# Will this change to a Trainium2 kernel pass its check?

The kernel runs 3 model parts in a row (tinystar, lstm, stablelm) on the 8 cores of one Trainium2 chip. It is written with Tile and Bass and kept as a source tree under src/, which a build step joins into one file. The check builds it, runs it in the instruction-level simulator with the race detector on, and compares the outputs with a reference. The source before the change passes.

## The change

~~~diff
--- a/src/common/exchange.py
+++ b/src/common/exchange.py
@@ -1,9 +1,9 @@
-from src.common.types import GROUP
+from concourse import mybir
+from concourse.libnrt import PhysicalAddress, logical_to_physical_core_id
+from concourse.replica_groups import get_dma_mask_from_physical
+from src.common.types import CORES, GROUP
 def gather(tc, out, mine, pattern, sizes=None, stream=None):
-    with tc.collective(replica_groups=GROUP, shared_outs=[out], sems=1, stream=stream) as cc:
-        (recv,) = cc.sems
-        inc = cc.remote_dma_broadcast_einops(out, mine, remote_sem=recv, repeat=pattern, sizes=sizes)
-        return cc.wait_inc(recv, inc, acquire=[out])
+    return gather_parts(tc, [(out, mine)], pattern, sizes, stream)[0]
 def gather_parts(tc, parts, pattern, sizes=None, stream=None):
     outs = [out for out, _ in parts]
     with tc.collective(replica_groups=GROUP, shared_outs=outs, sems=len(parts), stream=stream) as cc:
@@ -11,4 +11,24 @@
         for recv, (out, mine) in zip(cc.sems, parts):
             sent.append((recv, cc.remote_dma_broadcast_einops(out, mine, remote_sem=recv, repeat=pattern, sizes=sizes), out))
         return [cc.wait_inc(recv, inc, acquire=[out]) for recv, inc, out in sent]
+def route_to_first(arm):
+    rank = arm.logical % CORES
+    phys = logical_to_physical_core_id(arm.logical - rank, arm.node_id_4)
+    first = PhysicalAddress.from_phys(phys, arm.node_id_4)
+    return rank, first.pnc, first.rid, get_dma_mask_from_physical(arm.pa.phys, first.phys)
+def send_to_first(core, out, slot, mine, stream):
+    tc = core.tc
+    with tc.collective(replica_groups=GROUP, shared_outs=[out], sems=1, stream=stream) as cc:
+        (recv,) = cc.sems
+        total = {}
+        for arm in tc.SwitchCoreId([mybir.EngineType.Pool], n=128):
+            rank, pid, routing_id, mask = route_to_first(arm)
+            total.setdefault(arm.logical - rank, {})[rank] = bin(mask).count("1")
+            cc.remote_dma(slot(rank), mine, remote_sem=recv, pid=pid, routing_id=routing_id, dma_engine_mask=mask)
+        (arrived,) = {sum(engines.values()) for engines in total.values()}
+        for arm in tc.SwitchCoreId([mybir.EngineType.Pool], n=128):
+            if arm.logical % CORES == 0:
+                cc.wait_inc(recv, arrived, acquire=[out])
+def store_on_first(core, engine, out, source):
+    engine.dma_start(out=out, in_=source, cond=core.pid < 1)
 
--- a/src/tinystar/handover.py
+++ b/src/tinystar/handover.py
@@ -1,4 +1,4 @@
-from src.common.exchange import gather, gather_parts
+from src.common.exchange import gather_parts, send_to_first, store_on_first
 from src.common.types import BF16, P
 from src.tinystar.config import KT, TOKENS, WIDTH
 FIRST = 32
@@ -26,6 +26,7 @@
     return [out for out, _ in parts]
 def store_output(core, y0, out):
     rows = core.arena.tile("outputs", [P, 8, WIDTH], BF16, name="y0_all")
-    gather(core.tc, rows[:], y0[:], "R m d -> S m R d", stream="outputs")
-    core.nc.sync.dma_start(out=out[:, :].rearrange("(m c) d -> m (c d)", c=8), in_=rows[:].rearrange("m c d -> m (c d)"))
+    send_to_first(core, rows[:], lambda rank: rows[:, rank, :], y0[:], "outputs")
+    target = out[:, :].rearrange("(m c) d -> m (c d)", c=8)
+    store_on_first(core, core.nc.sync, target, rows[:].rearrange("m c d -> m (c d)"))
 
~~~

## Review

The diff replaces a broadcast gather of y0_all with sends to the first core and a conditional store. Which lines of src/ use gather, gather_parts, store_output, the stream named outputs, or SwitchCoreId, and does any other place use a one-core send like send_to_first?

~~~text
$ grep -rnE 'gather\(|gather_parts|store_output|"outputs"|SwitchCoreId|remote_dma|cond=|wait_inc|y0' src
src/tinystar/handover.py:1:from src.common.exchange import gather, gather_parts
src/tinystar/handover.py:7:    y0 = core.arena.tile("y0", [P, WIDTH], BF16, name="y0")
src/tinystar/handover.py:8:    core.nc.vector.tensor_copy(y0[:], x[:])
src/tinystar/handover.py:9:    return y0
src/tinystar/handover.py:10:def send_input(core, y0):
src/tinystar/handover.py:13:    banks = [arena.bank("narrow", [P, KT, TOKENS], BF16, turn=0, name="y0t_bank")]
src/tinystar/handover.py:15:        core.nc.tensor.transpose(banks[0][:, k, :], y0[:, k * P : (k + 1) * P], core_eye[:])
src/tinystar/handover.py:18:        packed = arena.tile("y0t", [P, KT, hi - lo], BF16, at=at, name=f"y0t{i}")
src/tinystar/handover.py:24:    marks = gather_parts(core.tc, flat, "R p f -> S p R f")
src/tinystar/handover.py:27:def store_output(core, y0, out):
src/tinystar/handover.py:28:    rows = core.arena.tile("outputs", [P, 8, WIDTH], BF16, name="y0_all")
src/tinystar/handover.py:29:    gather(core.tc, rows[:], y0[:], "R m d -> S m R d", stream="outputs")
src/tinystar/project.py:27:    mark = gather(core.tc, every[:], mine[:], "R (j m) f -> S (R m) j f", sizes={"m": 16})
src/schedule.py:42:        y0 = handover.round_output(core, x)
src/schedule.py:43:        xt = handover.send_input(core, y0)
src/schedule.py:49:        store_input = lambda: handover.store_output(core, y0, outs[0])
src/common/plan.py:52:_share("y0t", "hid")
src/common/plan.py:59:    ("outputs", 12288),
src/common/plan.py:67:_share("y0", "sx")
src/common/exchange.py:2:def gather(tc, out, mine, pattern, sizes=None, stream=None):
src/common/exchange.py:5:        inc = cc.remote_dma_broadcast_einops(out, mine, remote_sem=recv, repeat=pattern, sizes=sizes)
src/common/exchange.py:6:        return cc.wait_inc(recv, inc, acquire=[out])
src/common/exchange.py:7:def gather_parts(tc, parts, pattern, sizes=None, stream=None):
src/common/exchange.py:12:            sent.append((recv, cc.remote_dma_broadcast_einops(out, mine, remote_sem=recv, repeat=pattern, sizes=sizes), out))
src/common/exchange.py:13:        return [cc.wait_inc(recv, inc, acquire=[out]) for recv, inc, out in sent]
src/lstm/step.py:48:    mark = gather(core.tc, state[:], mine[:], "R p f -> S p R f", stream="state")
src/lstm/output.py:30:    gather(core.tc, rows[:], mine[:], "R (c j) u -> S (j c) R u", sizes={"c": 8}, stream="rows")
src/lstm/output.py:35:    rows = core.arena.tile("outputs", [SEQS, 8, n, P], BF16, name="y1_late")
src/lstm/output.py:38:    gather(core.tc, flat, mine, "R (c j) f -> S (j c) R f", sizes={"c": 8}, stream="outputs")
src/stablelm/output.py:14:    gather(core.tc, every[:].rearrange("p r i b -> p r (i b)"), flat, "R p f -> S p R f", stream="rows")
src/stablelm/output.py:21:    gather(core.tc, rows[:], mine[:], "R p f -> S p R f", stream="rows")
~~~

The grep listed lstm/output.py:35-38 as a second user of the arena name and the stream outputs, and no present one-core send in src. What does src/lstm/output.py do with that tile after the gather on every core, and where does it store?

~~~text
$ cat -n src/lstm/output.py | sed -n '1,50p'
1	from concourse import bass
2	from src.common.exchange import gather
3	from src.common.types import BF16, F32, P
4	from src.lstm.config import KT, SEQS, STEPS
5	EARLY = 2
6	def own_inputs(core, xt):
7	    mine = core.arena.tile("x_mine", [P, STEPS, SEQS], BF16, name="x_mine")
8	    at = first = 0
9	    for part in xt:
10	        n = part.shape[-1] // 12
11	        raw = core.arena.tile("x_raw", [P, 8, 12 * n], BF16, at=at, name=f"x_raw{first}")
12	        core.nc.scalar.dma_start(out=raw[:], in_=part[:, :, bass.ds(core.pid % 6, 1), :].squeeze(2))
13	        for t in range(n):
14	            out = mine[:, first + t, :].rearrange("p (c j) -> p c j", c=8)
15	            core.nc.gpsimd.tensor_copy(out, raw[:, :, 12 * t : 12 * (t + 1)])
16	        at, first = at + 192 * n, first + n
17	    return mine
18	def project_rows(core, t, x_mine, state, w_o, out):
19	    nc = core.nc
20	    bank = core.arena.bank("rows", [SEQS, P], F32, name=f"y1_{t}_bank")
21	    nc.tensor.matmul(bank[:], x_mine[:, t, :], core.consts.eye[:], start=True, stop=False)
22	    nc.tensor.matmul(bank[:], core.consts.ones[0:1, 0:SEQS], core.rows_late.at("lstm_b_o", 0, P), start=False, stop=False)
23	    for k in range(KT):
24	        nc.tensor.matmul(bank[:], state[:, k, :], w_o[:, k, :], start=False, stop=k == KT - 1)
25	    nc.vector.tensor_copy(out, bank[:])
26	def early_rows(core, t, x_mine, state, w_o, out):
27	    mine = core.arena.tile("y1_mine", [SEQS, P], BF16, at=256 * t, name=f"y1_mine{t}")
28	    project_rows(core, t, x_mine, state, w_o, mine[:])
29	    rows = core.arena.tile("y1", [SEQS, 8, P], BF16, at=2048 * t, name=f"y1_{t}")
30	    gather(core.tc, rows[:], mine[:], "R (c j) u -> S (j c) R u", sizes={"c": 8}, stream="rows")
31	    core.nc.sync.dma_start(out=out[SEQS * t : SEQS * (t + 1), :], in_=rows[:].rearrange("s r u -> s (r u)"))
32	    return rows
33	def late_rows(core, mine, out):
34	    n = STEPS - EARLY
35	    rows = core.arena.tile("outputs", [SEQS, 8, n, P], BF16, name="y1_late")
36	    flat = rows[:].rearrange("s r t u -> s r (t u)")
37	    mine = mine[:].rearrange("s t u -> s (t u)")
38	    gather(core.tc, flat, mine, "R (c j) f -> S (j c) R f", sizes={"c": 8}, stream="outputs")
39	    for t in range(n):
40	        step = out[SEQS * (EARLY + t) : SEQS * (EARLY + t + 1), :].rearrange("s (r u) -> s r u", u=P)
41	        core.nc.sync.dma_start(out=step, in_=rows[:, :, t, :])
~~~

Lines 35-38 show that y1_late takes the arena name outputs and the stream outputs that y0_all takes, so remote writes of y1_late may meet the y0_all store. Where in the library are collective, shared_outs, stream, remote_dma and wait_inc defined?

~~~text
$ grep -rnE 'def collective|shared_outs|def remote_dma|def wait_inc|def SwitchCoreId|stream:|stream=' lib/concourse
(library or docs, not printed)
~~~

The list was cut off; it pointed to integration.py and quad_alltoall.py, not to the class that TileContext.collective returns. Where does lib/concourse/tile.py define collective, remote_dma, wait_inc, SwitchCoreId and the handling of shared_outs?

~~~text
$ grep -rnE 'tile[a-z_]*\.pyi?|(def (collective|remote_dma\w*|wait_inc|SwitchCoreId|switch_core_id|_?handshake\w*|_?enter\w*)\(|shared_outs( and|\)|:| =| is| must|`)|class \w*Collective\w*)' lib/concourse/tile.py
(library or docs, not printed)
~~~

The grep pointed to lib/concourse/tile.py, with the collective context at 603, shared_outs at 692, remote_dma at 1108 and collective at 2266. What does the context's description promise on peers' readiness when a tile's bytes are handed to another collective on the same stream?

~~~text
$ cat -n lib/concourse/tile.py | sed -n '603,682p'
(library or docs, not printed)
~~~

The same grep pointed to tile.py 2266 for collective and 2329 for shared_outs. How do shared_outs and stream decide the barrier or handshake between cores, and which later writes does it order?

~~~text
$ cat -n lib/concourse/tile.py | sed -n '2335,2414p'
(library or docs, not printed)
~~~

Tile.py 2363-2364 asks for alternate_barrier_sems when the transfers of a body leave some cores of a group untied to others; send_to_first omits it. Hazards: early barrier counts, peer-specific receive counts, y1_late bytes over the y0_all store, and outs left unwritten elsewhere. In schedule.py, found by the first grep, what runs between store_output and late_rows, and on which outs?

~~~text
$ cat -n src/schedule.py | sed -n '1,75p'
1	from contextlib import ExitStack
2	from concourse import mybir
3	from src.common.core import Core
4	from src.common.stream import Stream
5	from src.common.vectors import Columns, Rows
6	from src.loads import bulk
7	from src.lstm import layer as lstm
8	from src.lstm import state as lstm_state
9	from src.lstm import weights as lstm_weights
10	from src.stablelm import layer as stablelm
11	from src.stablelm import weights as stablelm_weights
12	from src.stablelm.cache import Keys
13	from src.tinystar import handover
14	from src.tinystar import layer as tinystar
15	from src.tinystar import weights as tinystar_weights
16	BY_HAND = {mybir.EngineType.PE, mybir.EngineType.Activation, mybir.EngineType.DVE}
17	BUDGET = (4, 4, 5, 6, 6, 6, 6, 6)
18	def run(tc, ins, outs):
19	    with ExitStack() as stack:
20	        core = Core(stack, tc)
21	        stack.enter_context(tc.manual_schedule(engines=BY_HAND))
22	        x = tinystar.load_tokens(core, ins)
23	        core.stream = Stream(core, bulk(core, ins))
24	        core.stream.start("q0")
25	        core.load_consts()
26	        core.consts.load("eye")
27	        core.gains = Columns(core, "gains", tinystar_weights.gain_vectors(ins, ("g_a", "b_a")), core.nc.scalar)
28	        core.consts.cast("eye")
29	        core.gains.cast()
30	        core.rows = Rows(core, "rows", tinystar_weights.row_vectors(ins, ("b_k", "b_v", "b_q")), core.nc.scalar)
31	        core.consts.load("step", "spread", "split")
32	        loaded = []
33	        def load_rest():
34	            late = tinystar_weights.gain_vectors(ins, ("g_m", "b_m")) + tinystar_weights.hidden_bias(ins)
35	            core.gains_late = Columns(core, "gains_late", late + stablelm_weights.gain_vectors(ins), core.nc.sync)
36	            core.rows_tiny = Rows(core, "rows_tiny", tinystar_weights.row_vectors(ins, ("b_o", "b_down")), core.nc.sync)
37	            late = lstm_weights.row_vectors(ins, core.pid) + stablelm_weights.row_vectors(ins)
38	            core.rows_late = Rows(core, "rows_late", late, core.nc.sync)
39	            loaded.extend(lstm_state.load_state(core, ins))
40	        keys = Keys(core, "turn_keys")
41	        x = tinystar.run(core, x, load_rest, keys.turn_groups)
42	        y0 = handover.round_output(core, x)
43	        xt = handover.send_input(core, y0)
44	        keys.turn_groups(2)
45	        keys.role = "late"
46	        core.spare.add(keys.task())
47	        def start_stablelm(first, second):
48	            core.spare.add(stablelm.task(core, keys, ins, first, second, outs[2]))
49	        store_input = lambda: handover.store_output(core, y0, outs[0])
50	        lstm.run(core, loaded, xt, outs[1], start_stablelm, store_input, lambda t: BUDGET[t])
51	        core.spare.finish()
~~~

Schedule.py lines 48-50 pass store_output to lstm.run as store_input with outs[0]; they do not show what runs in between or where outs lie. Where does lstm call store_input and late_rows, and where are outs, core.pid and CORES set in src?

~~~text
$ grep -rnE 'store_input|late_rows|early_rows|step\.\w+\(|for t in|outs|\.pid\b|partition_id|CORES|GROUP|"y1_mine"|TileContext|advance|shared_hbm|addr_space|Shared|num_cores|_share\(|kind=' src
src/main.py:18:def tile_stack_tinystar_lstm_stablelm_kernel(tc, ins, outs):
src/main.py:19:    run(tc, ins, outs)
src/tinystar/layer.py:10:    core.nc.sync.dma_start(out=raw[:], in_=rows[bass.ds(core.pid, 1), :, :].squeeze(0))
src/tinystar/attend.py:65:        for t in range(1 if j == 2 * b + 1 else 0, TILES):
src/tinystar/attend.py:79:        for t in range(TILES):
src/tinystar/attend.py:90:        for t in range(TILES):
src/schedule.py:18:def run(tc, ins, outs):
src/schedule.py:37:            late = lstm_weights.row_vectors(ins, core.pid) + stablelm_weights.row_vectors(ins)
src/schedule.py:48:            core.spare.add(stablelm.task(core, keys, ins, first, second, outs[2]))
src/schedule.py:49:        store_input = lambda: handover.store_output(core, y0, outs[0])
src/schedule.py:50:        lstm.run(core, loaded, xt, outs[1], start_stablelm, store_input, lambda t: BUDGET[t])
src/common/core.py:9:        self.pid = tc.nc.partition_id()
src/common/consts.py:3:from src.common.types import BF16, CORES, F32, P
src/common/consts.py:12:            ("step", step[bass.ds(core.pid, 1), :, :].squeeze(0)),
src/common/consts.py:37:    c, mu = np.arange(CORES)[:, None, None], np.arange(16)[None, :, None]
src/common/consts.py:38:    key = (8 * np.arange(16)[None, :] + np.arange(CORES)[:, None]).reshape(1, 1, P)
src/common/consts.py:40:    return np.concatenate([table, np.full((CORES, 1, P), BIG)], axis=1).astype(np.float32)
src/common/plan.py:13:def _share(name, owner):
src/common/plan.py:49:_share("const_raw", "hid")
src/common/plan.py:50:_share("kv", "mixed")
src/common/plan.py:51:_share("x_first", "mix")
src/common/plan.py:52:_share("y0t", "hid")
src/common/plan.py:57:    ("y1_mine", 2048),
src/common/plan.py:67:_share("y0", "sx")
src/common/plan.py:68:_share("x_raw", "query_blocks")
src/common/plan.py:69:_share("y2_mine", "v_new")
src/common/plan.py:70:_share("smix", "spread_max")
src/common/exchange.py:1:from src.common.types import GROUP
src/common/exchange.py:3:    with tc.collective(replica_groups=GROUP, shared_outs=[out], sems=1, stream=stream) as cc:
src/common/exchange.py:8:    outs = [out for out, _ in parts]
src/common/exchange.py:9:    with tc.collective(replica_groups=GROUP, shared_outs=outs, sems=len(parts), stream=stream) as cc:
src/common/types.py:8:CORES = 8
src/common/types.py:9:GROUP = [list(range(CORES))]
src/lstm/output.py:12:        core.nc.scalar.dma_start(out=raw[:], in_=part[:, :, bass.ds(core.pid % 6, 1), :].squeeze(2))
src/lstm/output.py:13:        for t in range(n):
src/lstm/output.py:26:def early_rows(core, t, x_mine, state, w_o, out):
src/lstm/output.py:27:    mine = core.arena.tile("y1_mine", [SEQS, P], BF16, at=256 * t, name=f"y1_mine{t}")
src/lstm/output.py:33:def late_rows(core, mine, out):
src/lstm/output.py:39:    for t in range(n):
src/lstm/layer.py:3:from src.lstm.output import EARLY, early_rows, late_rows, own_inputs, project_rows
(61 lines in all)
~~~

The cut list showed CORES = 8, GROUP as one group of eight, core.pid as tc.nc.partition_id, and lstm/layer.py as importer of late_rows; it did not show the callers. What do the lines of src/lstm/layer.py place between store_input and late_rows, and does another collective tie the cores there?

~~~text
$ cat -n src/lstm/layer.py | sed -n '1,60p'
1	from src.common.types import BF16, P
2	from src.lstm.config import SEQS, STEPS
3	from src.lstm.output import EARLY, early_rows, late_rows, own_inputs, project_rows
4	from src.lstm.state import turn_state
5	from src.lstm.step import Gates, share_state
6	def run(core, loaded, xt, out, on_rows, store_input, budget):
7	    state, cell = turn_state(core, *loaded)
8	    stream = core.stream
9	    w_in, w_back, w_o = stream.get("w_in"), stream.get("w_back"), stream.get("lstm_o")
10	    x_mine = own_inputs(core, xt)
11	    late = core.arena.tile("y1_mine", [SEQS, STEPS - EARLY, P], BF16, at=512, name="y1_mine_late")
12	    gates = Gates(core, 0)
13	    gates.drive(xt, w_in)
14	    early, before = [], None
15	    for t in range(STEPS):
16	        gates.recur(state, w_back)
17	        cell, mine = gates.close(cell)
18	        before, state = state, share_state(core, t, mine)
19	        if t + 1 < STEPS:
20	            gates = Gates(core, t + 1)
21	            gates.drive(xt, w_in)
22	        if 0 < t <= EARLY:
23	            early.append(early_rows(core, t - 1, x_mine, before, w_o, out))
24	        elif t > EARLY:
25	            project_rows(core, t - 1, x_mine, before, w_o, late[:, t - 1 - EARLY, :])
26	        if t == EARLY:
27	            on_rows(*early)
28	        core.spare.fill(budget(t))
29	        if t == EARLY:
30	            store_input()
31	    project_rows(core, STEPS - 1, x_mine, state, w_o, late[:, STEPS - 1 - EARLY, :])
32	    late_rows(core, late, out)
~~~

Layer.py 15-32 place store_input at t == EARLY, then the remaining share_state steps, then late_rows; whether Pool's order keeps y1_late's signal behind those steps is open. Tile.py 727 was listed for wait_inc: is an arrival announced in one SwitchCoreId arm counted per core, so later signals on other cores do not wait?

~~~text
$ cat -n lib/concourse/tile.py | sed -n '727,806p'
(library or docs, not printed)
~~~

Tile.py 756-759 answer that arms may announce different totals and the join pads the others, so cores 1-7 wait for no y0 arrival. By tile.py 611-615 a ready signal waits, among others, until its own slots hold the arrivals declared on them up to then, settled ones aside. How many slots has the ring, and has a ready signal high priority?

~~~text
$ grep -rnE 'collective_slots\(|(COLLECTIVE|RING|SLOT)[A-Z_]*(SLOT|SEM|SIZE|RING)[A-Z_]* *[:=]|ring of (collective|[0-9])|collective_sem\w* *[:=]|num_collective\w*|slots in the ring|HIGH_PRIORITY|alternate_barrier_sems=True' lib/concourse
(library or docs, not printed)
~~~

Still open: where Pool places y1_late's ready signal, and whether outs on cores 1-7 are compared. The missing tie between y0_all's barrier and y1_late's barrier weighs most. Does the changed kernel end in a semaphore race?

## Verdict

1. The change replaces y0_all's eight-way broadcast by sends to core 0; the wait on recv stands in core 0's arm, and the store has cond core.pid < 1.
2. Receive count: tile.py 756-759 lets arms announce different totals and pads the others at the join, so cores 1-7 do not block. Closed for deadlock.
3. Bytes: y1_late takes the arena name outputs (output.py 35). Its ready signal carries the shared APs (tile.py 2353-2355), so core 0's store likely holds it back; this presumes a sound barrier.
4. Barrier count: output.py 38 uses stream outputs too, hence the same barrier semaphores (tile.py 618-620). Before, each core's next signal waited for its own y0 arrivals from all eight cores. Now cores 1-7 receive nothing and skip the store, so one may signal for y1_late while a slow peer still waits in y0's barrier; that signal can stand in for a missing one. Tile.py 2363-2364 asks for alternate_barrier_sems where the transfers leave some cores of a group untied to others; send_to_first omits it.
5. The share_state turns after store_input (layer.py 15-30) would likely order the signals if Pool kept y1_late's signal behind one of their barriers. It has high priority, the ring has 8 slots by default (tile.py 1478), and no line read shows such an order. Open, and likely fires.
6. Also open: outs[0] is unwritten on cores 1-7 if each is compared. Weighed lower.
Result: semaphore race.

Forecast: semaphore race.

## The check

~~~text
tile_stack_tinystar_lstm_stablelm.py: 36 modules, 1305 lines
E   concourse.bass_interp.WorkerRaceCondition: Worker process crashed during simulation: 1 (exit code 1), 2 (exit code 1), 5 (exit code 1), 6 (exit code 1), 7 (exit code 1), 8 (exit code 1)
E   Worker 1 raised bass_rust.SemaphoreRace: core 3 (I-3997) increments semaphore 252:monotonic_252 from 16 to 18 and is ordered neither after Pool (I-2543)'s wait for it >= 16 nor after core 4 (I-2536) (incremented it to 2), core 7 (I-2536) (incremented it to 4), core 1 (I-2536) (incremented it to 6), core 2 (I-2536) (incremented it to 8), core 5 (I-2536) (incremented it to 10), core 3 (I-2536) (incremented it to 12), core 6 (I-2536) (incremented it to 14), core 0 (I-2536) (incremented it to 16), which that wait counted: on hardware it may land first and be what that wait saw instead.
E   (The other workers' errors are in this exception's `raised`, and on stderr.)
1 failed
~~~

## Finding the cause

The check answered yes: core 3's I-3997 raises semaphore 252 from 16 to 18, unordered after Pool's I-2543 wait for 16. Tile.py 2363-2364 names alternate_barrier_sems for a body whose transfers leave some cores of a group untied to others. Which lines of tile.py make the barrier key and token depend on that flag?

~~~text
$ grep -rnE 'alternate_barrier_sems|def _barrier_keys|def _collective_token|_turn' lib/concourse/tile.py
(library or docs, not printed)
~~~

Lines 1854-1863 and 1873-1898 of tile.py build the barrier keys, and line 1998 speaks of a stream used with and without alternate_barrier_sems. May send_to_first carry the flag on the stream outputs while y1_late's gather does not, and what do 1990-2000 say in that case?

~~~text
$ cat -n lib/concourse/tile.py | sed -n '1975,2032p'
(library or docs, not printed)
~~~

The same grep pointed to tile.py 1854-1920 for the key. How does the key of a collective with the flag differ from that of one without it, for a named stream, and which of the two sets does each use take?

~~~text
$ cat -n lib/concourse/tile.py | sed -n '1852,1930p'
(library or docs, not printed)
~~~

The first grep over src/ had listed two uses of the stream outputs, in handover.py and in lstm/output.py; the changed handover.py passes the name by position. Which lines of src/ name the streams now, after the change?

~~~text
$ grep -rnE 'stream="|"outputs"|send_to_first|stream=stream' src
src/tinystar/handover.py:1:from src.common.exchange import gather_parts, send_to_first, store_on_first
src/tinystar/handover.py:28:    rows = core.arena.tile("outputs", [P, 8, WIDTH], BF16, name="y0_all")
src/tinystar/handover.py:29:    send_to_first(core, rows[:], lambda rank: rows[:, rank, :], y0[:], "outputs")
src/common/plan.py:59:    ("outputs", 12288),
src/common/exchange.py:9:    with tc.collective(replica_groups=GROUP, shared_outs=outs, sems=len(parts), stream=stream) as cc:
src/common/exchange.py:19:def send_to_first(core, out, slot, mine, stream):
src/common/exchange.py:21:    with tc.collective(replica_groups=GROUP, shared_outs=[out], sems=1, stream=stream) as cc:
src/lstm/step.py:48:    mark = gather(core.tc, state[:], mine[:], "R p f -> S p R f", stream="state")
src/lstm/output.py:30:    gather(core.tc, rows[:], mine[:], "R (c j) u -> S (j c) R u", sizes={"c": 8}, stream="rows")
src/lstm/output.py:35:    rows = core.arena.tile("outputs", [SEQS, 8, n, P], BF16, name="y1_late")
src/lstm/output.py:38:    gather(core.tc, flat, mine, "R (c j) f -> S (j c) R f", sizes={"c": 8}, stream="outputs")
src/stablelm/output.py:14:    gather(core.tc, every[:].rearrange("p r i b -> p r (i b)"), flat, "R p f -> S p R f", stream="rows")
src/stablelm/output.py:21:    gather(core.tc, rows[:], mine[:], "R p f -> S p R f", stream="rows")
~~~

Tile.py 1861-1863 give a flagged collective a key of its own, 1892 gives that key two sets, and 1993-1995 leave mixed use of a stream accepted while no entry is asked for. The grep shows outputs shared by handover.py 29 and output.py 38. Does the flag on send_to_first's collective remove the race?

The message names barrier semaphore 252: the eight first signals (I-2536), each adding 2, bring it to the 16 that Pool's I-2543 waits for, and core 3's next signal I-3997 takes it to 18. It is likely the barrier of stream outputs, used by y0_all (handover.py 29) and y1_late (output.py 38). The gather that the change removed made each core receive from all eight before its next signal. In send_to_first (exchange.py 21) only core 0's arm announces arrivals, and cores 1-7 receive nothing, so core 3 may signal for y1_late while worker 1, core 0, is not known to have finished its first wait. The collective was opened without alternate_barrier_sems, which tile.py 2363-2364 asks for where the transfers of a body leave some cores of a group untied to others.

~~~diff
--- a/src/common/exchange.py
+++ b/src/common/exchange.py
@@ -18,7 +18,7 @@
     return rank, first.pnc, first.rid, get_dma_mask_from_physical(arm.pa.phys, first.phys)
 def send_to_first(core, out, slot, mine, stream):
     tc = core.tc
-    with tc.collective(replica_groups=GROUP, shared_outs=[out], sems=1, stream=stream) as cc:
+    with tc.collective(replica_groups=GROUP, shared_outs=[out], sems=1, stream=stream, alternate_barrier_sems=True) as cc:
         (recv,) = cc.sems
         total = {}
         for arm in tc.SwitchCoreId([mybir.EngineType.Pool], n=128):
~~~

The y0_all barrier takes semaphores apart from those of y1_late, so no later signal should reach the count its wait needs, and the semaphore race should go away. The check likely passes; the remaining risk is outs[0] on cores 1-7, should the check compare it there.

~~~text
tile_stack_tinystar_lstm_stablelm.py: 36 modules, 1305 lines
Relative error of output 0 in the simulator: 4.516e-03
Relative error of output 1 in the simulator: 4.788e-03
Relative error of output 2 in the simulator: 5.883e-03
1 passed
~~~

## Why

In the changed src/common/exchange.py, send_to_first sends every core's y0 into core 0's y0_all, so cores 1-7 receive nothing in this collective, and no y0 arrival ties their next barrier signal to the other cores. It shared the stream outputs with the y1_late gather in src/lstm/output.py. The check raised SemaphoreRace: core 3's I-3997 took semaphore 252 from 16 to 18, unordered after Pool's I-2543 wait for 16. The message names neither tile nor stream; that these signals belong to y0_all and y1_late is likely. Adding only alternate_barrier_sems=True to send_to_first's collective made the check pass, which bears this out; no run isolated where Pool placed y1_late's signal.

In these runs, y0_all's collective passed beside y1_late's in one stream as an all-to-all gather, failed there as a send to core 0, and passed as that send with alternate_barrier_sems.

Read before the verdict: src/lstm/output.py:1-50, lib/concourse/tile.py:603-682, lib/concourse/tile.py:2335-2414, src/schedule.py:1-75, src/lstm/layer.py:1-60, lib/concourse/tile.py:727-806.
